# Will this change to a Trainium2 kernel pass its check?

The kernel runs 3 model parts in a row (gemma270, modernb, openelm) on the 8 cores of one Trainium2 chip. It is written with Tile and Bass and kept as a source tree under src/, which a build step joins into one file. The check builds it, runs it in the instruction-level simulator with the race detector on, and compares the outputs with a reference. The source before the change passes.

## The change

~~~diff
--- a/src/common/stream.py
+++ b/src/common/stream.py
@@ -47,10 +47,9 @@
                     self.piece += 1
                 self.sent += 1
             table[under_way[-1]].extend(t[:] for t in behind)
-    def free(self, *tensors, behind=()):
+    def free(self, *tensors):
         for tensor in tensors:
             del self.live[tensor.name]
-        self.send(behind=behind)
 def packed(matrix, rows=128):
     return matrix.rearrange("(p c) n -> p c n", p=rows)
 def blocks(matrix, rows=128):
--- a/src/schedule.py
+++ b/src/schedule.py
@@ -80,7 +80,8 @@
         query.project(k, l, t, w)
     for t in (a, b):
         query.roots(k, l, t)
-    k.stream.free(w.k, w.v, w.q, behind=[pl.keys[B], pl.vals[B]])
+    k.stream.free(w.k, w.v, w.q)
+    k.stream.send(behind=[pl.keys[B], pl.vals[B]])
     if l == 0:
         constants(k)
     else:
@@ -89,6 +90,7 @@
         k.stream.free(k.kpast)
     attend(k, l, a, b, w)
     k.stream.free(w.o)
+    k.stream.send()
     gate.multiply(k, l, a, w, 0)
     norm.post(k, f"g{l}_out", b, OUT[B], pl.norm[2 + l])
     gate.multiply(k, l, a, w, 1)
@@ -101,13 +103,14 @@
             if t is b and i < 3:
                 gate.multiply(k, l, b, w, i + 1)
     k.stream.free(w.gate, w.up)
+    if l == 0:
+        k.stream.send(1)
     nc.scalar.preload_act_table_set("natural_log_exp_and_others")
     proj.down(k, l, a, w)
     proj.down(k, l, b, w, range(2))
     norm.post(k, f"g{l}_down", a, DOWN[A], pl.norm[6 + l])
     proj.down(k, l, b, w, range(2, 5))
-    if l == 0:
-        k.stream.free(w.down)
+    k.stream.free(w.down)
     if l == 0:
         norm.pre(k, f"g{l}_down", a, DOWN[A][2], pl.norm[1])
     norm.post(k, f"g{l}_down", b, DOWN[B], pl.norm[6 + l])
@@ -134,7 +137,7 @@
     enter.pick(k, b, 40, 32)
     enter.hand(k, 4)
     enter.receive(k)
-    k.stream.free(k.gw[1].down, behind=[k.m.own, k.m.halo])
+    k.stream.send(behind=[k.m.own, k.m.halo])
     m_norm.center(k, HALO)
     m_norm.center(k, OWN)
     m_norm.residual(k)
@@ -142,6 +145,7 @@
     m_qkv.queries(k, w)
     m_qkv.values(k, w)
     k.stream.free(w.k, w.q, w.v)
+    k.stream.send()
     landing = nc.dram_tensor("y0_all", [8, 160, D], BF16)
     for t, bank in ((a, 5), (b, 6)):
         g = t.g
@@ -156,10 +160,13 @@
     m_attn.mix(k)
     m_out.project(k, w)
     k.stream.free(w.o)
+    k.stream.send()
     m_mlp.gate(k, w)
     k.stream.free(w.gate, w.up)
+    k.stream.send()
     m_mlp.down(k, w)
     k.stream.free(w.down)
+    k.stream.send()
 def openelm(k):
     nc, pl, w = k.nc, k.e, k.ew
     exchange.gather(k.tc, (pl.last[:], k.m.rows[40:, :], "R p f -> S p R f", {}))
@@ -168,11 +175,9 @@
     nc.sync.dma_start(k.outs[1][:, :], landing[:, :, :].rearrange("r p f -> (r p) f"))
     e_qkv.enter(k)
     e_qkv.project(k, w)
-    k.stream.free(w.q, w.k, w.v)
     e_qkv.turn(k)
     e_attn.soft(k)
     e_attn.mix(k, w)
-    k.stream.free(w.vals)
     e_out.project(k, w)
     exchange.gather(k.tc, (pl.every[:], pl.send[:], "R p f -> S p R f", {}))
     e_mlp.gate(k, w)
~~~

## Review

The change moves the send call out of free in src/common/stream.py and into selected places in src/schedule.py. This read asks how send, free and the live table work in src/common/stream.py, and what behind and the piece count do.

~~~text
$ cat -n src/common/stream.py | sed -n '1,80p'
1	from src.common.arena import BF16
2	RING, PIECE, WINDOW = 32, 5 * 1024, 3
3	class Load:
4	    def __init__(self, tensor, dst, src, span):
5	        self.tensor, self.dst, self.src, self.span = tensor, dst, src, span
6	    def pieces(self):
7	        count = self.dst.shape[1]
8	        step = max(1, PIECE * count // (self.span.stop - self.span.start))
9	        return [slice(i, min(i + step, count)) for i in range(0, count, step)]
10	class Stream:
11	    def __init__(self, k):
12	        self.k, self.shelf, self.loads, self.sent, self.piece, self.live = k, k.arena.shelf["ring"], [], 0, 0, {}
13	        self.sems = [k.tc.alloc_semaphore(f"stream{i}") for i in range(RING)]
14	    def plan(self, name, shape, src, rows=None, view=None):
15	        size = 2
16	        for n in shape[1:]:
17	            size *= n
18	        if self.shelf.at + size > self.shelf.end:
19	            self.shelf.reopen()
20	        first = self.shelf.at
21	        tensor = self.shelf.put(name, shape, BF16)
22	        self.loads.append(Load(tensor, view(tensor[:]) if view else tensor[:rows], src, range(first, self.shelf.at)))
23	        return tensor
24	    def ready(self, most):
25	        out = []
26	        for load in self.loads[self.sent : self.sent + (most or len(self.loads))]:
27	            if any(load.span.start < other.stop and other.start < load.span.stop for other in self.live.values()):
28	                break
29	            self.live[load.tensor.name] = load.span
30	            out.append(load)
31	        return out
32	    def send(self, most=None, behind=()):
33	        nc, loads, table, under_way = self.k.nc, self.ready(most), {}, []
34	        if not loads:
35	            return
36	        with self.k.tc.tile_critical(name=f"stream{self.sent}", done=table):
37	            if behind:
38	                nc.sync.keepalive_nop([nc.sync.lower_ap(t[:]) for t in behind])
39	            for load in loads:
40	                for piece in load.pieces():
41	                    if len(under_way) >= WINDOW:
42	                        nc.sync.wait_ge(*under_way[-WINDOW])
43	                    sem = self.sems[self.piece % RING]
44	                    under_way.append((sem, 16 * sum(sem is other for other, _ in under_way) + 16))
45	                    nc.sync.dma_start(load.dst[:, piece], load.src[:, piece]).then_inc(sem, 16)
46	                    table[under_way[-1]] = [load.tensor[:]]
47	                    self.piece += 1
48	                self.sent += 1
49	            table[under_way[-1]].extend(t[:] for t in behind)
50	    def free(self, *tensors, behind=()):
51	        for tensor in tensors:
52	            del self.live[tensor.name]
53	        self.send(behind=behind)
54	def packed(matrix, rows=128):
55	    return matrix.rearrange("(p c) n -> p c n", p=rows)
56	def blocks(matrix, rows=128):
57	    return matrix.rearrange("(c p) n -> p c n", p=rows)
58	def groups(matrix, each, rows=128):
59	    return matrix.rearrange("(c p e) n -> p c e n", p=rows, e=each)
60	def grouped(each):
61	    return lambda t: t.rearrange("p (c e) n -> p c e n", e=each)
~~~

Those lines show that send takes loads in planned order until one overlaps a live span, and that free (lines 50-53) deletes live names and then sends. The next question is where src/schedule.py makes its first send.

~~~text
$ cat -n src/schedule.py | sed -n '1,80p'
1	from functools import partial
2	from src.common import consts, exchange, gains, matrices
3	from src.common.arena import BF16, Arena
4	from src.common.order import Lanes
5	from src.common.stream import Stream
6	from src.gemma import attn, gate, kv, load, norm, plan, proj, query, rows
7	from src.gemma.config import A, B, D, DOWN, ENTER, GROUPS, OUT
8	from src.modernb import attn as m_attn, enter, mlp as m_mlp, norm as m_norm, out as m_out, plan as m_plan, qkv as m_qkv
9	from src.modernb.config import HALO, OWN
10	from src.openelm import attn as e_attn, cache, mlp as e_mlp, out as e_out, plan as e_plan, qkv as e_qkv
11	class Kernel:
12	    def __init__(self, tc, ins, outs):
13	        self.tc, self.nc, self.ins, self.outs = tc, tc.nc, ins, outs
14	        self.arena, self.lanes = Arena(tc.nc), Lanes(tc)
15	        self.stream = Stream(self)
16	        self.c, self.sq = consts.Consts(self), matrices.Matrices(self)
17	        self.turn64 = self.sq.turn
18	        self.g = plan.Plan(self)
19	        self.gw = [plan.Weights(self, 0)]
20	        self.kpast = e_plan.past(self, "k_past")
21	        self.gw.append(plan.Weights(self, 1))
22	        self.m, self.mw = m_plan.Plan(self), m_plan.Weights(self)
23	        self.e, self.ew = e_plan.Plan(self), e_plan.Weights(self)
24	def run(tc, ins, outs):
25	    with tc.manual_schedule():
26	        k = Kernel(tc, ins, outs)
27	        start(k)
28	        for l in range(2):
29	            gemma(k, l)
30	        modernb(k)
31	        openelm(k)
32	def start(k):
33	    nc, pl, bank = k.nc, k.g, k.arena.bank
34	    pid = {queue: queue.partition_id() for queue in (nc.sync, nc.scalar)}
35	    load.rows(k, pl.tok[A], nc.sync, pid[nc.sync])
36	    load.small(k, nc.scalar)
37	    k.stream.send(3)
38	    load.turns(k, pl.tok[A], nc.scalar, pid[nc.scalar])
39	    load.rows(k, pl.tok[B], nc.scalar, pid[nc.scalar])
40	    load.turns(k, pl.tok[B], nc.sync, pid[nc.sync])
41	    load.places(k, pid[nc.sync])
42	    matrices.load(k)
43	    enter.small(k, pid[nc.sync])
44	    cache.small(k, pid[nc.sync])
45	    consts.build(k)
46	    nc.scalar.preload_act_table_set("natural_log_exp_and_others")
47	    load.enter(k, pl.tok[A])
48	    gains.turn(k, pl.norm, bank[6])
49	    norm.pre(k, "g0", pl.tok[A], (ENTER[A][2], 0), pl.norm[0])
50	    load.angles(k, pl.tok[A])
51	    gains.turn(k, pl.knorm, bank[6])
52	    gains.turn(k, pl.qnorm, bank[7])
53	    load.mask(k)
54	def enter_b(k):
55	    pl = k.g
56	    load.enter(k, pl.tok[B])
57	    norm.pre(k, "g0", pl.tok[B], (ENTER[B][2], 0), pl.norm[0])
58	    load.angles(k, pl.tok[B])
59	def constants(k):
60	    bank = k.arena.bank
61	    matrices.build(k)
62	    enter.mask(k)
63	    enter.angles(k, (0, 2))
64	    cache.angles(k, 1)
65	    for i, g in enumerate((k.m.norm, k.m.norm2, k.e.norm, k.e.norm2, k.e.qnorm, k.e.knorm)):
66	        gains.turn(k, g, bank[5 + i % 3])
67	    cache.constants(k)
68	def gemma(k, l):
69	    nc, pl, w = k.nc, k.g, k.gw[l]
70	    a, b = (pl.tok[g] for g in GROUPS)
71	    for t in (a, b):
72	        if l == 0 and t is b:
73	            enter_b(k)
74	        kv.project(k, l, t, w)
75	        exchange.gather(
76	            k.tc,
77	            (pl.keys[t.g][:].rearrange("p r e n -> p r (e n)"), t.ks[:].rearrange("p e n -> p (e n)"), "R p f -> S p R f", {}),
78	            (pl.vals[t.g][:], t.vs[:], "R (c p) f -> S (R p) c f", {"p": 16}),
79	        )
80	        query.project(k, l, t, w)
~~~

This read asks which free calls in lines 81-160 of src/schedule.py lose their send.

~~~text
$ cat -n src/schedule.py | sed -n '81,160p'
81	    for t in (a, b):
82	        query.roots(k, l, t)
83	    k.stream.free(w.k, w.v, w.q, behind=[pl.keys[B], pl.vals[B]])
84	    if l == 0:
85	        constants(k)
86	    else:
87	        for i in range(9):
88	            cache.transpose(k, k.kpast, i)
89	        k.stream.free(k.kpast)
90	    attend(k, l, a, b, w)
91	    k.stream.free(w.o)
92	    gate.multiply(k, l, a, w, 0)
93	    norm.post(k, f"g{l}_out", b, OUT[B], pl.norm[2 + l])
94	    gate.multiply(k, l, a, w, 1)
95	    norm.pre(k, f"g{l}_out", b, OUT[B][2], pl.norm[4 + l])
96	    nc.scalar.preload_act_table_set("gelu_apprx_tanh_and_others")
97	    gate.multiply(k, l, b, w, 0)
98	    for t in (a, b):
99	        for i in range(t.g.turns):
100	            gate.gelu(k, l, t, i)
101	            if t is b and i < 3:
102	                gate.multiply(k, l, b, w, i + 1)
103	    k.stream.free(w.gate, w.up)
104	    nc.scalar.preload_act_table_set("natural_log_exp_and_others")
105	    proj.down(k, l, a, w)
106	    proj.down(k, l, b, w, range(2))
107	    norm.post(k, f"g{l}_down", a, DOWN[A], pl.norm[6 + l])
108	    proj.down(k, l, b, w, range(2, 5))
109	    if l == 0:
110	        k.stream.free(w.down)
111	    if l == 0:
112	        norm.pre(k, f"g{l}_down", a, DOWN[A][2], pl.norm[1])
113	    norm.post(k, f"g{l}_down", b, DOWN[B], pl.norm[6 + l])
114	    if l == 0:
115	        norm.pre(k, f"g{l}_down", b, DOWN[B][2], pl.norm[1])
116	def attend(k, l, a, b, w):
117	    pl, of = k.g, {i: t for t in (a, b) for i in t.g.tiles}
118	    score, soft, mix = ({i: partial(f, k, l, of[i], i) for i in of} for f in (attn.score, attn.soft, attn.mix))
119	    scale, turn = ({i: partial(f, k, l, i) for i in of} for f in (attn.scale, attn.turn))
120	    score[0](), score[1](), soft[0](), soft[1]()
121	    scale[0](), score[2](), turn[0](), soft[2]()
122	    scale[1](), score[3](), turn[1](), mix[0](), soft[3]()
123	    scale[2](), score[4](), turn[2](), mix[1](), soft[4]()
124	    scale[3](), turn[3](), mix[2](), scale[4](), turn[4](), mix[3]()
125	    proj.out(k, l, a, w)
126	    mix[4]()
127	    norm.post(k, f"g{l}_out", a, OUT[A], pl.norm[2 + l])
128	    proj.out(k, l, b, w)
129	    norm.pre(k, f"g{l}_out", a, OUT[A][2], pl.norm[4 + l])
130	def modernb(k):
131	    nc, pl, w = k.nc, k.m, k.mw
132	    a, b = (k.g.tok[g] for g in GROUPS)
133	    enter.pick(k, a, 8, 32)
134	    enter.pick(k, b, 40, 32)
135	    enter.hand(k, 4)
136	    enter.receive(k)
137	    k.stream.free(k.gw[1].down, behind=[k.m.own, k.m.halo])
138	    m_norm.center(k, HALO)
139	    m_norm.center(k, OWN)
140	    m_norm.residual(k)
141	    m_qkv.keys(k, w)
142	    m_qkv.queries(k, w)
143	    m_qkv.values(k, w)
144	    k.stream.free(w.k, w.q, w.v)
145	    landing = nc.dram_tensor("y0_all", [8, 160, D], BF16)
146	    for t, bank in ((a, 5), (b, 6)):
147	        g = t.g
148	        rows.turn(k, t, bank)
149	        exchange.gather(k.tc, (landing[:, g.first : g.first + g.n, :], t.rows[:], "R p f -> S R p f", {}))
150	        first, end = g.first // 2, (g.first + g.n) // 2
151	        for r in range(8):
152	            dst = k.outs[0][:, :].rearrange("(i r q) d -> r i q d", r=8, q=2)[r, first:end]
153	            nc.sync.dma_start(dst, landing[r, g.first : g.first + g.n, :].rearrange("(i q) d -> i q d", q=2))
154	    m_attn.score(k)
155	    m_attn.turn(k)
156	    m_attn.mix(k)
157	    m_out.project(k, w)
158	    k.stream.free(w.o)
159	    m_mlp.gate(k, w)
160	    k.stream.free(w.gate, w.up)
~~~

The change deletes two openelm frees, leaving the send after w.down as the last. A weight unsent before its reader is the first hazard. Which weights, in which order and shapes, does src/gemma/plan.py plan?

~~~text
$ cat -n src/gemma/plan.py | sed -n '1,80p'
1	from src.common.arena import F32, P
2	from src.common.gains import Gains
3	from src.common.stream import grouped, groups, packed
4	from src.gemma.config import CH, D, EACH, GROUPS, HALVES, HEADS, HT
5	class Tokens:
6	    def __init__(self, k, g):
7	        self.g, self.n = g, g.n
8	    def early(self, work):
9	        n, s = self.n, "_" + self.g.name
10	        self.turns = work("g_turns" + s, [n, 2, P])
11	        self.cos = work("g_cos" + s, [P, n])
12	        self.sin = work("g_sin" + s, [P, 2, n])
13	        self.kg = work("g_kg" + s, [P, HALVES, n])
14	        self.ksq = work("g_ksq" + s, [P, HALVES, n])
15	        self.kt = work("g_kt" + s, [P, HALVES, n], F32)
16	        self.ku = work("g_ku" + s, [P, HALVES, n], F32)
17	        self.rk = work("g_rk" + s, [P, n], F32)
18	        self.ks = work("g_ks" + s, [P, HALVES, n])
19	        self.vs = work("g_vs" + s, [n, 256])
20	        self.q = work("g_q" + s, [P, HALVES, n // 32, HEADS, 32])
21	        self.rq = work("g_rq" + s, [P, n // 32], F32)
22	        self.mix = work("g_mix" + s, [P, HALVES, HEADS, n])
23	    def late(self, shelf):
24	        work, n, s = shelf.put, self.n, "_" + self.g.name
25	        self.sq = work("g_sq" + s, [P, CH, n])
26	        self.rs = work("g_rs" + s, [P, n], F32)
27	        self.y = work("g_y" + s, [P, CH, n], F32)
28	        self.h = work("g_h" + s, [P, CH, n])
29	        self.x = work("g_x" + s, [P, CH, n], F32)
30	        self.rows = work("g_rows" + s, [n, D])
31	        back = shelf.at
32	        self.qg = work("g_qg" + s, [P, HALVES, HEADS, n])
33	        self.qsq = work("g_qsq" + s, [P, HALVES, n // 32, HEADS, 32])
34	        self.qt = work("g_qt" + s, [P, HALVES, HEADS, n])
35	        self.qu = work("g_qu" + s, [P, HALVES, HEADS, n])
36	        end, shelf.at = shelf.at, back
37	        self.gel = [work(f"g_gel{i}" + s, [P, HT // self.g.turns, n]) for i in range(2)]
38	        self.hid = work("g_hid" + s, [P, HT, n])
39	        assert shelf.at <= end
40	        shelf.at = end
41	class Plan:
42	    def __init__(self, k):
43	        work, wire, const = (k.arena.shelf[n].put for n in ("work", "wire", "const"))
44	        self.tok = {g: Tokens(k, g) for g in GROUPS}
45	        self.p = [work(f"g_p{i}", [P, 1280]) for i in range(2)]
46	        self.pt = [work(f"g_pt{i}", [P, 10, P]) for i in range(2)]
47	        self.diag = [work(f"g_diag{i}", [P, P]) for i in range(2)]
48	        self.stat = [work(f"g_stat{i}", [P, 16], F32) for i in range(2)]
49	        for t in self.tok.values():
50	            t.early(work)
51	        for t in self.tok.values():
52	            t.late(k.arena.shelf["work"])
53	        self.keys = {g: wire(f"g_keys_{g.name}", [P, 8, HALVES, g.n]) for g in GROUPS}
54	        self.vals = {g: wire(f"g_vals_{g.name}", [P, g.n // 16, 256]) for g in GROUPS}
55	        self.causal = const("g_causal", [P, 256])
56	        self.places = k.arena.shelf["side"].put("g_places", [P, 257], F32)
57	        self.norm = Gains(k, "g_norm", ["gemma270_g_" + n for n in ("a", "a2", "m", "m2")], D, CH, 1.0, D**0.5)
58	        self.qnorm = Gains(k, "g_qnorm", ["gemma270_g_qn"], 256, 1, 0.0, 16.0 * 0.0625)
59	        self.knorm = Gains(k, "g_knorm", ["gemma270_g_kn"], 256, 1, 0.0, 16.0)
60	class Weights:
61	    def __init__(self, k, layer):
62	        def plan(name, rows, cols, each=None):
63	            src = k.ins["gemma270_w_" + name][layer, :, :]
64	            shape = [P, rows // P, cols]
65	            return k.stream.plan(f"g{layer}_{name}", shape, groups(src, each), view=grouped(each)) if each else k.stream.plan(f"g{layer}_{name}", shape, packed(src))
66	        self.k, self.v, self.q = plan("k", D, 256), plan("v", D, 256), plan("q", D, 1024)
67	        self.o = plan("o", 1024, D, HALVES)
68	        self.gate, self.up, self.down = plan("gate", D, 2048), plan("up", D, 2048), plan("down", 2048, D, EACH)
~~~

Lines 60-68 of src/gemma/plan.py plan k, v, q, o, gate, up and down per layer; spans need the chunk counts and the ring bounds. Where does src/common/arena.py place the ring shelf, and what do put and reopen do?

~~~text
$ cat -n src/common/arena.py | sed -n '1,80p'
1	from concourse import mybir
2	F32, BF16 = mybir.dt.float32, mybir.dt.bfloat16
3	WIDTH = {F32: 4, BF16: 2}
4	P = 128
5	MAP = {
6	    "const": (0, 5 * 1024),
7	    "wire": (5 * 1024, 13 * 1024),
8	    "post": (18 * 1024, 7424),
9	    "work": (25 * 1024 + 256, 47 * 1024),
10	    "side": (72 * 1024 + 256, 17 * 1024),
11	    "cache": (89 * 1024 + 256, 10 * 1024),
12	    "ring": (99 * 1024 + 256, 108 * 1024),
13	}
14	PSUM = (2, 2, 1, 1, 1, 1)
15	class Shelf:
16	    def __init__(self, arena, name):
17	        self.arena, self.name = arena, name
18	        first, size = MAP[name]
19	        self.first, self.at, self.end = arena.base + first, arena.base + first, arena.base + first + size
20	    def reopen(self):
21	        self.at = self.first
22	    def put(self, name, shape, dtype=BF16):
23	        size = WIDTH[dtype]
24	        for n in shape[1:]:
25	            size *= n
26	        here = self.at
27	        self.at = here + (size + 31) // 32 * 32
28	        assert self.at <= self.end, f"shelf {self.name} is full at {name}: {self.at - self.end} bytes over"
29	        return self.arena.at(name, shape, dtype, here)
30	class Arena:
31	    def __init__(self, nc):
32	        self.nc = nc
33	        total = max(first + size for first, size in MAP.values())
34	        self.base = (nc.sbuf_base + 63) // 64 * 64
35	        nc.alloc_sbuf_tensor("slab", [P, self.base - nc.sbuf_base + total], mybir.dt.uint8)
36	        self.shelf = {name: Shelf(self, name) for name in MAP}
37	        self.bank = []
38	        for size in PSUM:
39	            tensor = nc.alloc_psum_tensor(f"psum{len(self.bank)}", [P, 512 * size], F32)
40	            self.bank += [Bank(tensor, i) for i in range(size)]
41	    def at(self, name, shape, dtype, offset):
42	        return self.nc.alloc_sbuf_tensor_at(name, list(shape), dtype, offset=offset)
43	class Bank:
44	    def __init__(self, psum, i):
45	        self.psum, self.first = psum, 512 * i
46	    def __getitem__(self, _):
47	        return self.psum[:]
48	def wide(bank, dims, at=0):
49	    return cut(bank.psum[:, bank.first + at :], dims)
50	def half(bank, dims):
51	    return cut(bank.psum[:, bank.first : bank.first + 512].bitcast(BF16), dims)
52	def cut(ap, dims):
53	    size = 1
54	    for n in dims:
55	        size *= n
56	    ap = ap[:, :size]
57	    if len(dims) == 1:
58	        return ap
59	    names = "abcde"[: len(dims)]
60	    return ap.rearrange(f"p ({' '.join(names)}) -> p {' '.join(names)}", **dict(zip(names, dims)))
~~~

Line 12 of src/common/arena.py gives the ring 108 KiB; lines 20-29 show that put stacks offsets and reopen returns to the start. Which tensors does src/openelm/plan.py plan in the stream, k_past among them, and with what shapes?

~~~text
$ cat -n src/openelm/plan.py | sed -n '1,80p'
1	from src.common.arena import F32, P
2	from src.common.gains import Gains
3	from src.common.stream import blocks, grouped, groups, packed
4	from src.openelm.config import ALL, CH, COLS, D, EACH, HP, HT, KT, KV, NT, OWN, PAIRS, QT, ROWS, SENT
5	class Plan:
6	    def __init__(self, k):
7	        k.arena.shelf["wire"].reopen()
8	        wire, work, side, const, post = (k.arena.shelf[n].put for n in ("wire", "work", "side", "const", "post"))
9	        self.raw = side("e_raw", [ALL, 512], F32)
10	        self.pick = const("e_pick", [ALL, OWN])
11	        self.tail = const("e_tail", [1, P + KT * COLS])
12	        self.angles = side("e_angles", [2, 4, 32])
13	        self.turn = const("e_turn", [P, 2], F32)
14	        self.norm = Gains(k, "e_norm", ["openelm_g_a"], D, EACH, 0.0, D**0.5, "cache")
15	        self.norm2 = Gains(k, "e_norm2", ["openelm_g_m"], D, EACH, 0.0, D**0.5, "cache")
16	        self.qnorm = Gains(k, "e_qnorm", ["openelm_g_qn"], P, 1, 0.0, 8.0 * 0.125, "cache")
17	        self.knorm = Gains(k, "e_knorm", ["openelm_g_kn"], P, 1, 0.0, 8.0, "cache")
18	        k.arena.shelf["cache"].reopen()
19	        self.keys = k.arena.shelf["cache"].put("e_keys", [P, PAIRS, KT // 2, ROWS + 1])
20	        self.q2 = side("e_q2", [P, OWN, KV, 2, 4])
21	        self.last = wire("e_last", [ALL, 8, 768])
22	        k.arena.shelf["work"].reopen()
23	        self.x = work("e_x", [P, CH, OWN], F32)
24	        self.sq = work("e_sq", [P, CH, OWN])
25	        self.rs = work("e_rs", [P, OWN], F32)
26	        self.xr = work("e_xr", [P, CH, OWN], F32)
27	        self.h = work("e_h", [P, CH, OWN])
28	        self.qk, self.qksq, self.q = (work("e_" + n, [P, NT, OWN]) for n in ("qk", "qksq", "q"))
29	        self.rqk, self.qt, self.qu = (work("e_" + n, [P, NT, OWN], F32) for n in ("rqk", "qt", "qu"))
30	        self.v = work("e_v", [OWN, KV * 64])
31	        self.top = work("e_top", [ROWS + 1, COLS])
32	        self.m = work("e_m", [COLS, 1], F32)
33	        self.diag = work("e_diag", [COLS, COLS])
34	        self.low = work("e_low", [ROWS + 1, COLS], F32)
35	        self.soft = work("e_soft", [ROWS + 1, PAIRS, KT, 4], F32)
36	        self.p = work("e_p", [ROWS + 1, PAIRS, KT, 4])
37	        self.inv = work("e_inv", [64, COLS], F32)
38	        self.head = work("e_head", [64, OWN, KV, 4])
39	        self.mix = work("e_mix", [P, QT, OWN])
40	        self.x1 = work("e_x1", [P, CH, OWN], F32)
41	        self.send = post("e_send", [P, SENT], F32)
42	        self.every = post("e_every", [P, 8, SENT], F32)
43	        self.gate, self.hid = (work("e_" + n, [HP, HT, ALL]) for n in ("gate", "hid"))
44	        self.part = post("e_part", [P, CH * ALL])
45	        self.parts = post("e_parts", [P, 8, CH * ALL])
46	        self.y = work("e_y", [P, CH, ALL])
47	        self.rows = work("e_rows", [ALL, D])
48	def past(k, name):
49	    src = k.ins["openelm_" + name][:, :, :, :].rearrange("b k (p t) d -> p (b k) (t d)", p=ROWS)
50	    return k.stream.plan("e_" + name, [P, PAIRS, KT * 64], src, rows=ROWS)
51	class Weights:
52	    def __init__(self, k):
53	        ins, plan = k.ins, k.stream.plan
54	        self.vals = past(k, "v_past")
55	        def rows(n, width):
56	            return plan("e_w" + n, [P, CH, width], groups(ins["openelm_w_" + n][:, :], EACH), view=grouped(EACH))
57	        self.q, self.k, self.v = rows("q", 768), rows("k", 192), rows("v", 192)
58	        self.o = plan("e_wo", [P, QT, D], blocks(ins["openelm_w_o"][:, :]))
59	        self.gate, self.up = rows("gate", HT * HP), rows("up", HT * HP)
60	        self.down = plan("e_wdown", [HP, HT, D], packed(ins["openelm_w_down"][:, :], HP))
~~~

Lines 48-60 of src/openelm/plan.py plan vals, q, k, v, o, gate, up and down last in the stream. ModernBERT weights come between; which weights, in which order and shapes, does src/modernb/plan.py plan?

~~~text
$ cat -n src/modernb/plan.py | sed -n '1,80p'
1	from src.common.arena import F32, P
2	from src.common.gains import Gains
3	from src.common.stream import blocks, grouped, groups, packed
4	from src.modernb.config import ALL, CH, D, EACH, HALO, HT, OWN, PAIRS
5	class Plan:
6	    def __init__(self, k):
7	        k.arena.shelf["work"].reopen()
8	        work, side, const = (k.arena.shelf[n].put for n in ("work", "side", "const"))
9	        self.odd = side("m_odd", [P, 5, 80])
10	        self.hand = side("m_hand", [80, 640])
11	        self.own, self.halo = side("m_own", [OWN, D]), side("m_halo", [HALO, D])
12	        self.turns = {OWN: side("m_turns_own", [OWN, 2, P]), HALO: side("m_turns_halo", [HALO, 2, P])}
13	        self.cos, self.sin = side("m_cos", [P, ALL]), side("m_sin", [P, ALL])
14	        self.q = side("m_q", [P, PAIRS, P])
15	        self.band = const("m_band", [P, ALL])
16	        self.places = side("m_places", [P, 2 * ALL + 1], F32)
17	        self.norm = Gains(k, "m_norm", ["modernb_g_a"], D, CH, 0.0, 1.0, "cache")
18	        self.norm2 = Gains(k, "m_norm2", ["modernb_g_m"], D, CH, 0.0, D**0.5, "cache")
19	        self.stat = {OWN: work("m_stat_own", [OWN, 16], F32), HALO: work("m_stat_halo", [HALO, 16], F32)}
20	        self.flat = {OWN: work("m_flat_own", [OWN, D]), HALO: work("m_flat_halo", [HALO, D])}
21	        self.x = work("m_x", [P, CH, OWN], F32)
22	        self.h = {OWN: work("m_h_own", [P, CH, OWN]), HALO: work("m_h_halo", [P, CH, HALO])}
23	        self.kb, self.kt, self.ku = (work("m_" + n, [P, PAIRS, ALL]) for n in ("kb", "kt", "ku"))
24	        self.k = work("m_k", [P, PAIRS, ALL])
25	        self.qb, self.qt, self.qu = (work("m_" + n, [P, PAIRS, OWN]) for n in ("qb", "qt", "qu"))
26	        self.v = {OWN: work("m_v_own", [OWN, D]), HALO: work("m_v_halo", [HALO, D])}
27	        self.p = work("m_p", [P, PAIRS, ALL])
28	        self.pt = {OWN: work("m_pt_own", [OWN, PAIRS, P]), HALO: work("m_pt_halo", [HALO, PAIRS, P])}
29	        self.diag = work("m_diag", [P, PAIRS, P])
30	        self.soft = work("m_soft", [P, 4, PAIRS], F32)
31	        self.mix = work("m_mix", [P, PAIRS, OWN])
32	        self.xb = work("m_xb", [P, CH, OWN])
33	        self.c, self.sq = work("m_c", [P, CH, OWN], F32), work("m_sq", [P, CH, OWN])
34	        self.mean, self.rs = work("m_mean", [P, OWN], F32), work("m_rs", [P, OWN], F32)
35	        self.h2 = work("m_h2", [P, CH, OWN])
36	        self.gel = [work(f"m_gel{i}", [P, 3, OWN]) for i in range(2)]
37	        self.hid = work("m_hid", [P, HT, OWN])
38	        self.y = work("m_y", [P, CH, OWN])
39	        self.rows = work("m_rows", [OWN, D])
40	class Weights:
41	    def __init__(self, k):
42	        def plan(name, rows, cols, split=packed):
43	            return k.stream.plan("m_w" + name, [P, rows // P, cols], split(k.ins["modernb_w_" + name][:, :]))
44	        self.k, self.q, self.v = (plan(n, D, D) for n in "kqv")
45	        self.o = plan("o", D, D, blocks)
46	        self.gate, self.up = plan("gate", D, 1152), plan("up", D, 1152)
47	        self.down = k.stream.plan("m_wdown", [P, HT, D], groups(k.ins["modernb_w_down"][:, :], EACH), view=grouped(EACH))
~~~

The shapes in src/openelm/plan.py and src/gemma/plan.py use named constants, so the ring offsets are still open. Which values do the config files give D, CH, HT, HP, EACH, PAIRS, KT, QT and the rest?

~~~text
$ grep -rnE '^[A-Z_, 0-9]+ = |^    [A-Z]+ = ' src
src/modernb/norm.py:6:ALU = mybir.AluOpType
src/modernb/config.py:1:D, CH = 768, 6
src/modernb/config.py:2:PAIRS, RUNS = 6, 3
src/modernb/config.py:3:HT, EACH = 9, 3
src/modernb/config.py:4:EPS = 1e-5
src/modernb/config.py:5:OWN, HALO = 64, 128
src/modernb/config.py:6:ALL = OWN + HALO
src/modernb/config.py:7:ROWS_EACH = 8
src/modernb/config.py:8:NORM = {HALO: 4, OWN: 5}
src/modernb/config.py:9:RESIDUAL = 6
src/modernb/config.py:10:KEYS, TURNED = (0, 1, 2), (3, 4, 5)
src/modernb/config.py:11:QUERY = (6, 7)
src/modernb/config.py:12:VALS = {HALO: (0, 1), OWN: (4, 5)}
src/modernb/config.py:13:SCORE, TURN = (2, 3, 6), (0, 1, 4)
src/modernb/config.py:14:MIX, OUT, MEAN, SUMS = 7, 5, 6, 4
src/modernb/config.py:15:GATE = (0, 1, 2, 3)
src/modernb/config.py:16:DOWN, ROWS = 7, 5
src/modernb/mlp.py:5:ACT = mybir.ActivationFunctionType
src/modernb/mlp.py:6:ALU = mybir.AluOpType
src/modernb/attn.py:5:ACT = mybir.ActivationFunctionType
src/modernb/attn.py:6:ALU = mybir.AluOpType
src/modernb/attn.py:7:AX = mybir.AxisListType
src/modernb/enter.py:6:ALU = mybir.AluOpType
src/modernb/qkv.py:5:ACT = mybir.ActivationFunctionType
src/modernb/qkv.py:6:ALU = mybir.AluOpType
src/modernb/out.py:6:ALU = mybir.AluOpType
src/gemma/proj.py:5:ACT = mybir.ActivationFunctionType
src/gemma/norm.py:6:ALU = mybir.AluOpType
src/gemma/query.py:6:ACT = mybir.ActivationFunctionType
src/gemma/query.py:7:ALU = mybir.AluOpType
src/gemma/config.py:1:D, CH = 640, 5
src/gemma/config.py:2:HEADS, HALVES = 4, 2
src/gemma/config.py:3:HT = 16
src/gemma/config.py:4:EPS = 1e-6
src/gemma/config.py:11:A, B = Group("a", 0, 64, 2), Group("b", 64, 96, 4)
src/gemma/config.py:12:GROUPS = (A, B)
src/gemma/config.py:13:OWNER = [g for g in GROUPS for _ in g.keys]
src/gemma/config.py:14:EACH = 4
src/gemma/config.py:15:ENTER = {A: (0, 2, 4), B: (5, 6, 7)}
src/gemma/config.py:16:KV = {A: (0, 1, 4), B: (5, 6, 7)}
(101 lines in all)
~~~

The listing gave gemma and ModernBERT constants (D 640, HT 16; D 768, CH 6, HT 9) and was cut after line 16 of src/gemma/config.py, before src/openelm/config.py. Which values does src/openelm/config.py give CH, D, PAIRS, KT, QT, HT, HP and ROWS?

~~~text
$ cat -n src/openelm/config.py | sed -n '1,40p'
1	D, CH, EACH = 1536, 12, 4
2	OWN, ALL = 3, 24
3	QT, KV = 6, 3
4	NT = QT + 2
5	ROWS, KT = 120, 8
6	PAIRS = OWN * KV
7	COLS = PAIRS * 4
8	HT, HP = 4, 112
9	SENT = CH * OWN // 2 + CH * OWN
10	EPS = 1e-6
11	CACHE = (6, 7)
12	ENTER = (0, 1)
13	QKV, VALS, SUMS, TURNED, SWAPPED = 2, 3, 4, 5, 6
14	SCORE, TOP, SPREAD, TOTAL, MIX, BOTH = 0, 1, 2, 3, 4, 5
15	OUT, NORM = 7, 6
16	GATE, DOWN, SUM, FINAL = (0, 1), 2, 3, (4, 5)
~~~

The lines gave every size for the ring offsets. By them every load still seems sent ahead of its reader, so the open hazards are lost ordering waits, reuse of stream semaphores and blocking on sync. Line 4 of src/schedule.py points to src/common/order.py. Which lanes, semaphore sets and done tables does src/common/order.py use, and how are tiles listed?

~~~text
$ cat -n src/common/order.py | sed -n '1,60p'
1	LANES = ("pe", "act", "dve", "pool", "load")
2	SETS = 8
3	class Lanes:
4	    def __init__(self, tc):
5	        self.sets = [{lane: tc.alloc_semaphore(f"s{i}_{lane}") for lane in LANES} for i in range(SETS)]
6	        self.turn = 0
7	    def next(self):
8	        self.turn += 1
9	        return self.sets[self.turn % SETS]
10	class Section:
11	    def __init__(self, k, name):
12	        self.k, self.name = k, name
13	        self.count, self.seen, self.table = dict.fromkeys(LANES, 0), {}, {}
14	    def __enter__(self):
15	        self.sems = self.k.lanes.next()
16	        self.guard = self.k.tc.tile_critical(name=self.name, done=self.table)
17	        self.guard.__enter__()
18	        return self
19	    def __exit__(self, *error):
20	        return self.guard.__exit__(*error)
21	    def mark(self, lane, inst, by=1):
22	        inst.then_inc(self.sems[lane], by)
23	        self.count[lane] += by
24	        return lane, self.count[lane]
25	    def pe(self, inst):
26	        return self.mark("pe", inst)
27	    def act(self, inst):
28	        return self.mark("act", inst)
29	    def dve(self, inst):
30	        return self.mark("dve", inst)
31	    def pool(self, inst):
32	        return self.mark("pool", inst)
33	    def load(self, inst):
34	        return self.mark("load", inst, 16)
35	    def wait(self, engine, *points):
36	        for lane, n in points:
37	            if self.seen.get((id(engine), lane), 0) < n:
38	                self.seen[id(engine), lane] = n
39	                engine.wait_ge(self.sems[lane], n)
40	    def done(self, point, *tensors):
41	        lane, n = point
42	        listed = {t[:].tensor.name: t[:] for t in tensors}
43	        self.table.setdefault((self.sems[lane], n), []).extend(listed.values())
44	    def ends(self, **lanes):
45	        for lane in LANES:
46	            if self.count[lane]:
47	                self.done((lane, self.count[lane]), *lanes.pop(lane, ()))
48	        assert not lanes, f"{self.name}: no marks on {list(lanes)}"
~~~

A load may now overwrite a weight whose reader lists it badly. Does the pe count in src/gemma/gate.py cover the last matmul on gate and up?

~~~text
$ cat -n src/gemma/gate.py | sed -n '1,45p'
1	from concourse import mybir
2	from src.common.arena import wide
3	from src.common.order import Section
4	from src.gemma.config import CH, EACH, GATE, HT
5	ACT = mybir.ActivationFunctionType
6	ALU = mybir.AluOpType
7	def multiply(k, l, t, w, i):
8	    nc, n, tiles = k.nc, t.n, HT // t.g.turns
9	    banks = [k.arena.bank[j] for j in GATE[t.g][i]]
10	    with Section(k, f"g{l}_gate_{t.g.name}{i}") as s:
11	        for bank, wt in zip(banks, (w.gate, w.up)):
12	            for j in range(tiles):
13	                block, each = divmod(tiles * i + j, EACH)
14	                cols = slice(512 * block + each, 512 * block + 512, EACH)
15	                for ch in range(CH):
16	                    mm = nc.tensor.matmul(wide(bank, [tiles, n])[:, j, :], wt[:, ch, cols], t.h[:, ch, :], start=ch == 0, stop=ch == CH - 1)
17	        s.pe(mm)
18	        s.ends(pe=[w.gate, w.up, t.h, *banks])
19	def gelu(k, l, t, i):
20	    nc, n, gel, tiles = k.nc, t.n, t.gel[i % 2], HT // t.g.turns
21	    bg, bu = (k.arena.bank[j] for j in GATE[t.g][i])
22	    with Section(k, f"g{l}_gelu_{t.g.name}{i}") as s:
23	        s.wait(nc.vector, s.act(nc.scalar.activation(gel[:], wide(bg, [tiles, n]), ACT.Gelu_apprx_tanh)))
24	        s.dve(nc.vector.tensor_tensor(t.hid[:, tiles * i : tiles * i + tiles, :], gel[:], wide(bu, [tiles, n]), ALU.mult))
25	        s.ends(act=[bg, gel], dve=[bu, gel, t.hid])
~~~

The l=1 send after w.o loads mk and mq over k_past; does the pe mark of transpose in src/openelm/cache.py come after its last read of past?

~~~text
$ cat -n src/openelm/cache.py | sed -n '20,46p'
20	        s.ends(load=[pl.raw, pl.angles, *(g.raw for g in (pl.norm, pl.norm2, pl.qnorm, pl.knorm))])
21	def constants(k):
22	    nc, pl = k.nc, k.e
23	    with Section(k, "e_constants") as s:
24	        nc.gpsimd.tensor_copy(pl.pick[:], pl.raw[:, 480 : 480 + OWN])
25	        nc.gpsimd.tensor_copy(pl.tail[:], pl.raw[:1, :416])
26	        nc.gpsimd.memset(pl.q2[:], 0.0)
27	        s.pool(nc.gpsimd.memset(pl.keys[:, :, :, ROWS:], 0.0))
28	        s.ends(pool=[pl.raw, pl.pick, pl.tail, pl.q2, pl.keys])
29	def angles(k, bank):
30	    nc, pl, bank = k.nc, k.e, k.arena.bank[bank]
31	    with Section(k, "e_angles") as s:
32	        flat = half(bank, [2])
33	        s.wait(nc.vector, s.pe(nc.tensor.transpose(flat, pl.angles[:].rearrange("i a b -> i (a b)"), k.c.ident(2))))
34	        s.dve(nc.vector.tensor_copy(pl.turn[:], flat))
35	        s.ends(pe=[pl.angles, k.c.eye, bank], dve=[pl.turn, bank])
36	def transpose(k, past, i):
37	    nc, pl, bank = k.nc, k.e, k.arena.bank[CACHE[i % 2]]
38	    with Section(k, f"e_cache{i}") as s:
39	        flat = half(bank, [KT // 2, ROWS])
40	        for t in range(KT // 2):
41	            mm = nc.tensor.transpose(flat[:, t, :], past[:ROWS, i, 128 * t : 128 * t + 128], k.c.ident(ROWS))
42	        s.wait(nc.vector, s.pe(mm))
43	        s.dve(nc.vector.tensor_copy(pl.keys[:, i, :, :ROWS], flat))
44	        s.ends(pe=[past, k.c.eye, bank], dve=[pl.keys, bank])
~~~

The lines showed pe marks after the last matmul on gate and up and after the last read of past. By offsets and order no unsent, overlapped or blocked load was found; open are the library code and the engines of the exchange. Does the changed kernel pass?

## Verdict

1. The change splits send from free: g1_up, g1_down, mk to mo and mgate to vals load later; the openelm frees vanish.
2. Unsent weight: with the ring of 110592 bytes, g1_up (40960-61440) and g1_down (61440-81920) go at the layer 1 send after roots, before gate.multiply. mk (81920-91136) stops there on k_past (87040-96256); it goes with mq, mv and mo after w.o. mgate (9216-23040) stops on g1_gate (20480-40960), so mgate to eq go in modernb; ek to eo follow w.k, w.q, w.v; egate to edown follow gate and up. Each precedes its reader, and its free where it has one.
3. Overwrite: ready() refuses live spans. Readers list weights after their last matmul: gate.py 18, cache.py 44.
4. Semaphores: the largest section has 23 pieces for 32 semaphores.
5. Blocking: the layer 1 send newly makes sync wait for keys[B] and vals[B]; their gather is traced earlier. modernb waited for own and halo before.
6. Blocking weighs most; the engines inside the exchange were not read, so it stays open, likely harmless.

Forecast: passes.

## The check

~~~text
tile_stack_gemma270_modernb_openelm.py: 36 modules, 1653 lines
Relative error of output 0 in the simulator: 5.856e-03
Relative error of output 1 in the simulator: 6.640e-03
Relative error of output 2 in the simulator: 7.021e-03
1 passed
~~~

## What the pass rests on

The answer is yes: the changed kernel passed, with output errors from 5.856e-03 to 7.021e-03. The layer 1 send after roots carries loads where the same place formerly sent none. Does the run fail if k_past is no longer live at that send, so that mk and mq may overwrite it before the transposes?

At the layer 1 send after the root sections, the live span of k_past (87040-96256 in the ring) stops the stream before mk (81920-91136). That keeps mk and mq (91136-100352) from being loaded ahead of the nine cache transposes, which read k_past later. If k_past is freed before the send, both loads precede the transposes in traced order. The read check should then stop the run at a transpose of past, cache.py line 41.

~~~diff
--- a/src/schedule.py
+++ b/src/schedule.py
@@ -81,13 +81,14 @@
     for t in (a, b):
         query.roots(k, l, t)
     k.stream.free(w.k, w.v, w.q)
+    if l == 1:
+        k.stream.free(k.kpast)
     k.stream.send(behind=[pl.keys[B], pl.vals[B]])
     if l == 0:
         constants(k)
     else:
         for i in range(9):
             cache.transpose(k, k.kpast, i)
-        k.stream.free(k.kpast)
     attend(k, l, a, b, w)
     k.stream.free(w.o)
     k.stream.send()
~~~

The build should succeed, and the simulator should report that e_k_past is read where m_wk or m_wq wrote last (potentially conflicting or uninitialized bytes).

~~~text
tile_stack_gemma270_modernb_openelm.py: 36 modules, 1654 lines
Relative error of output 0 in the simulator: 5.856e-03
Relative error of output 1 in the simulator: 6.640e-03
Relative error of output 2 in the simulator: 5.302e-02
E   AssertionError: relative error 5.301976e-02 > 2e-2 in output 2
E   assert 0.05301975852777587 < 0.02
1 failed
~~~

## Why

In src/common/stream.py, ready() stops at the first load whose span overlaps a live one. At the changed layer 1 send after the roots, k_past is still live, so g1_up and g1_down go and mk stops; mk and mq, whose spans overlap k_past, go only with the send after w.o, traced behind the nine transposes. With k_past freed before the first of these sends, output 2 failed at 5.302e-02 against 2e-2, while outputs 0 and 1 kept their errors. The runs do not isolate which load did the damage, nor the new wait on keys[B] and vals[B].

The forecast was wrong in expecting the read check to stop the run at a transpose; the printed failure was the comparison of output 2.

In these runs, freeing k_past after its transposes held, and freeing it before the send ahead of them failed.

Read before the verdict: src/common/stream.py:1-80, src/schedule.py:1-80, src/schedule.py:81-160, src/gemma/plan.py:1-80, src/common/arena.py:1-80, src/openelm/plan.py:1-80, src/modernb/plan.py:1-80, src/openelm/config.py:1-40, src/common/order.py:1-60, src/gemma/gate.py:1-45, src/openelm/cache.py:20-46.
